# Will this change to a Trainium2 kernel pass its check?

The kernel runs 3 model parts in a row (switch, bloom560, glmedge) on the 8 cores of one Trainium2 chip. It is written with Tile and Bass and kept as a source tree under src/, which a build step joins into one file. The check builds it, runs it in the instruction-level simulator with the race detector on, and compares the outputs with a reference. The source before the change passes.

## The change

~~~diff
--- a/src/bloom560/sections.py
+++ b/src/bloom560/sections.py
@@ -60,9 +60,8 @@
         glm_load.load_down(k)
         nc.scalar.preload_act_table_set(LN_EXP)
         glm_mlp.fold(k, loaded, "gate", range(8))
-        glm_mlp.fold(k, loaded, "up", range(4))
         done = mlp.down(k, gelu, late)
         glm_front.scale(k, *glm_front.round_rows(k, done))
         finished(k, k.dve, "z4", "ps", "w3g")
-        glm_mlp.fold(k, loaded, "up", range(4, 8))
+        glm_mlp.fold(k, loaded, "up", range(8))
 
--- a/src/glmedge/mlp.py
+++ b/src/glmedge/mlp.py
@@ -18,19 +18,20 @@
         last = v.scalar_tensor_tensor(w[:, 0, t, :], w[:, 1, t, :], a.g3f[:, 1, t : t + 1], w[:, 0, t, :], op0=ALU.mult, op1=ALU.add)
     dve(last)
 def turn(k):
-    nc, a = k.nc, k.a
-    for odd, bank, eng, c, copy in ((0, 2, nc.vector, k.dve, nc.vector.tensor_copy), (1, 7, nc.scalar, k.act, nc.scalar.copy)):
+    nc, a, act = k.nc, k.a, k.act
+    for half, bank in enumerate((2, 7)):
         out = a.bank(bank, dtype=BF)[:, 0:512]
         for t in range(4):
-            last = nc.tensor.transpose(out[:, 128 * t : 128 * t + 128], a.x4n[:, 2 * t + odd :: KT], a.ident[:])
-        k.pe.wait(eng, k.pe(last))
-        c.wait(nc.tensor, c(copy(a.x4[:, odd::2, :], out.rearrange("p (k r) -> p k r", k=4))))
+            last = nc.tensor.transpose(out[:, 128 * t : 128 * t + 128], a.x4n[:, 4 * half + t :: KT], a.ident[:])
+        k.pe.wait(nc.scalar, k.pe(last))
+        copied = act(nc.scalar.copy(a.x4[:, 4 * half : 4 * half + 4, :], out.rearrange("p (k r) -> p k r", k=4)))
+    act.wait(nc.tensor, copied)
 def gate_up(k):
     nc, a, pe, v, s, dve, act = k.nc, k.a, k.pe, k.nc.vector, k.nc.scalar, k.dve, k.act
     hid = a.hid3[:].rearrange("p m t -> p (m t)")
     ticks = []
-    for first, n in ((0, 4), (4, 2)):
-        for i, w in enumerate((a.w3g, a.w3u)):
+    for i, w in enumerate((a.w3g, a.w3u)):
+        for first, n in ((0, 4), (4, 2)):
             for m in range(first, first + n):
                 out = a.bank(3 + 2 * i + first // 4)[:, 128 * (m % 4) : 128 * (m % 4) + 128]
                 for t in range(KT):
--- a/src/glmedge/sections.py
+++ b/src/glmedge/sections.py
@@ -6,10 +6,10 @@
         k, "glm_mlp",
         pe="ps w3g w3u x4n x4 own3 y1b hid3 wd3 zeros ident",
         act="ps zeros gate3 part3 x4",
-        dve="ps gate3 hid3 part3 x4",
+        dve="ps gate3 hid3 part3",
     ):
         k.nc.scalar.preload_act_table_set("silu_and_others")
-        touch(k, pe="w3g wd3 own3 y1b", act="gate3 part3", dve="x4 hid3")
+        touch(k, pe="w3g wd3 own3 y1b", act="x4 gate3 part3")
         warm(k, 3, 10)
         mlp.turn(k)
         warm(k, 3, 3)
~~~

## Review

The diff reorders mlp.turn, gate_up and the point where the up half of fold runs. In the whole of src/glmedge/mlp.py around its one hunk: which waits stand between fold, turn, gate_up and the activation, and which engine runs each instruction?

~~~text
$ cat -n src/glmedge/mlp.py | sed -n '1,80p'
1	from src.common.arena import BF
2	from src.common.kernel import ACTF, ALU
3	from src.glmedge.config import FT, KT
4	BANKS = (0, 1, 2, 7)
5	def fold(k, loaded, name, tiles):
6	    a, v, dve = k.a, k.nc.vector, k.dve
7	    if "g" in loaded:
8	        for ticket in loaded.pop("g"):
9	            v.wait_ge(*ticket)
10	        dve.wait(v, dve(v.tensor_copy(a.g3f[:], a.g3[:])))
11	    for ticket in loaded.pop(name, ()):
12	        v.wait_ge(*ticket)
13	    w = a.w3g if name == "gate" else a.w3u
14	    for t in tiles:
15	        last = v.tensor_scalar_mul(w[:, 0, t, :], w[:, 0, t, :], a.g3f[:, 0, t : t + 1])
16	    dve.wait(v, dve(last))
17	    for t in tiles:
18	        last = v.scalar_tensor_tensor(w[:, 0, t, :], w[:, 1, t, :], a.g3f[:, 1, t : t + 1], w[:, 0, t, :], op0=ALU.mult, op1=ALU.add)
19	    dve(last)
20	def turn(k):
21	    nc, a = k.nc, k.a
22	    for odd, bank, eng, c, copy in ((0, 2, nc.vector, k.dve, nc.vector.tensor_copy), (1, 7, nc.scalar, k.act, nc.scalar.copy)):
23	        out = a.bank(bank, dtype=BF)[:, 0:512]
24	        for t in range(4):
25	            last = nc.tensor.transpose(out[:, 128 * t : 128 * t + 128], a.x4n[:, 2 * t + odd :: KT], a.ident[:])
26	        k.pe.wait(eng, k.pe(last))
27	        c.wait(nc.tensor, c(copy(a.x4[:, odd::2, :], out.rearrange("p (k r) -> p k r", k=4))))
28	def gate_up(k):
29	    nc, a, pe, v, s, dve, act = k.nc, k.a, k.pe, k.nc.vector, k.nc.scalar, k.dve, k.act
30	    hid = a.hid3[:].rearrange("p m t -> p (m t)")
31	    ticks = []
32	    for first, n in ((0, 4), (4, 2)):
33	        for i, w in enumerate((a.w3g, a.w3u)):
34	            for m in range(first, first + n):
35	                out = a.bank(3 + 2 * i + first // 4)[:, 128 * (m % 4) : 128 * (m % 4) + 128]
36	                for t in range(KT):
37	                    last = nc.tensor.matmul(out, w[:, 0, t, 128 * m : 128 * m + 128], a.x4[:, t, :], start=t == 0, stop=t == KT - 1)
38	            tick = pe(last)
39	            pe.wait(v if i else s, tick)
40	            lo, hi = 128 * first, 128 * (first + n)
41	            if i == 0:
42	                gate = act(s.activation(a.gate3[:, lo:hi], a.bank(3 + first // 4)[:, 0 : hi - lo], ACTF.Silu))
43	            else:
44	                act.wait(v, gate)
45	                ticks.append(dve(v.tensor_tensor(hid[:, lo:hi], a.gate3[:, lo:hi], a.bank(5 + first // 4)[:, 0 : hi - lo], op=ALU.mult)))
46	    return ticks
47	def down(k, hid):
48	    nc, a, pe = k.nc, k.a, k.pe
49	    for n in range(4):
50	        last = nc.tensor.matmul(a.bank(BANKS[n]), a.own3[0:32, :], a.y1b[0:32, 512 * (n % 2) : 512 * (n % 2) + 512], start=True, stop=False)
51	    for n in range(4):
52	        for m in range(FT):
53	            k.dve.wait(nc.tensor, hid[m // 4])
54	            last = nc.tensor.matmul(a.bank(BANKS[n]), a.hid3[:, m, :], a.wd3[:, m, 512 * n : 512 * n + 512], start=False, stop=m == FT - 1)
55	        eng, c, copy = (nc.vector, k.dve, nc.vector.tensor_copy) if n % 2 else (nc.scalar, k.act, nc.scalar.copy)
56	        pe.wait(eng, pe(last))
57	        c(copy(a.part3[:, 512 * n : 512 * n + 512], a.bank(BANKS[n])))
58	def add_up(k):
59	    nc, a, pe = k.nc, k.a, k.pe
60	    for n in range(4):
61	        cols, out = slice(512 * n, 512 * n + 512), a.bank(BANKS[n])[0:16, :]
62	        tick = pe(nc.tensor.matmul(out, a.same16[:], a.parts3[:, cols], start=True, stop=True))
63	        eng, c, copy = (nc.vector, k.dve, nc.vector.tensor_copy) if n % 2 else (nc.scalar, k.act, nc.scalar.copy)
64	        pe.wait(eng, tick)
65	        c(copy(a.y2b[0:16, cols], out))
66	    return tick
~~~

mlp.py lines 5-19 show fold running on DVE with two passes per tile range and a dve self-wait between them; lines 32-45 show gate_up using banks 3 to 6. Those lines do not show what makes the PE wait for fold. Following the first hunk: what surrounds the fold calls in src/bloom560/sections.py?

~~~text
$ cat -n src/bloom560/sections.py | sed -n '1,70p'
1	from src.bloom560 import attention, front, load, mlp, outproj, prepare
2	from src.common.kernel import ACTF
3	from src.common.norm import LN_EXP
4	from src.common.order import finished, section
5	from src.common.warm import touch, warm
6	from src.glmedge import front as glm_front
7	from src.glmedge import load as glm_load
8	from src.glmedge import mlp as glm_mlp
9	from src.switch import combine
10	def begin(k):
11	    with section(
12	        k, "bloom_norm",
13	        pe="ps comb back_in ident z2 zeros",
14	        act="ps zeros y0b mv2 z2t",
15	        dve="y0b st2 mv2 z2 qa2 qb2 v2",
16	    ):
17	        touch(k, pe="comb", act="z2t", dve="y0b z2")
18	        k.act.wait(k.nc.scalar, k.act(k.nc.scalar.activation(k.a.y0b[:, 767:768], k.a.zeros[:, 0:1], ACTF.Copy)))
19	        front.norm(k, *combine.combine(k))
20	        finished(k, k.dve, "z2t", "ps")
21	        prepare.pad(k)
22	def attend(k):
23	    with section(
24	        k, "bloom_attention",
25	        pe="ps ident wqkv2 zall2_0 zall2_1 vt2 qa2 qb2 k2 p2 pt2 v2 nat2 zeros",
26	        act="ps zeros bias2 qa2 vt2 v2 s2 negm2 p2 pt2",
27	        dve="ps bias2 qb2 k2 alibi2 negm2 s2 pt2 rec2 nat2 mix2",
28	        pool="strip3",
29	    ):
30	        glm_front.constants(k)
31	        def loads():
32	            load.load_up(k, (2, 7))
33	            load.load_row_biases(k)
34	            load.load_down(k, range(4))
35	        touch(k, pe="wqkv2", act="qa2 vt2 v2 p2", dve="k2 qb2 s2 mix2")
36	        warm(k, 3, 16)
37	        attention.attention(k, loads)
38	def feed(k):
39	    nc = k.nc
40	    with section(
41	        k, "bloom_mlp",
42	        pe="ps zeros ones brow2 ident y0b got2 wo2 z3 h3t hid2 y1b " + " ".join(f"wd2_{i}" for i in range(8)),
43	        act="ps zeros mv2 shift2 z3 h3t gm2f bm2f hid2 cols r3",
44	        dve="st2 mv2 shift2 z3 h3t gm2f bm2f junk3 r3 strip3 g3 g3f w3u",
45	    ):
46	        gain = glm_load.load_gain(k)
47	        touch(k, pe="wo2 wu2_0 wu2_1 wu2_3 wu2_4 wu2_5 wu2_6 wd2_0 wd2_1", act="hid2", dve="z3 h3t")
48	        warm(k, 2, 12)
49	        ticks = outproj.project(k)
50	        k.pe.wait(nc.sync, ticks[0])
51	        late = load.load_down(k, range(4, 8))
52	        k.pe.wait(nc.sync, ticks[1])
53	        loaded = glm_load.load_gate_up(k) | {"g": gain}
54	        ready = outproj.norm(k, ticks)
55	        glm_front.own_rows(k)
56	        finished(k, k.dve, "own3")
57	        gelu = mlp.up(k, ready)
58	        finished(k, k.pe, *(f"wu2_{i}" for i in range(8)))
59	        k.pe.wait(nc.sync, k.pe.n)
60	        glm_load.load_down(k)
61	        nc.scalar.preload_act_table_set(LN_EXP)
62	        glm_mlp.fold(k, loaded, "gate", range(8))
63	        glm_mlp.fold(k, loaded, "up", range(4))
64	        done = mlp.down(k, gelu, late)
65	        glm_front.scale(k, *glm_front.round_rows(k, done))
66	        finished(k, k.dve, "z4", "ps", "w3g")
67	        glm_mlp.fold(k, loaded, "up", range(4, 8))
~~~

sections.py line 66 calls finished with k.dve for "z4", "ps" and "w3g" and line 67 folds up after it; the section's dve list at line 44 has w3u. Those lines do not show what finished, section and touch cover. The name's import on line 4 points to src/common/order.py: how does each tile's dependence get declared and counted?

~~~text
$ cat -n src/common/order.py | sed -n '1,60p'
1	from contextlib import contextmanager
2	class Counter:
3	    def __init__(self, tc, name, engine):
4	        self.sem, self.engine, self.n = tc.alloc_semaphore(name), engine, 0
5	        self.seen = {}
6	    def __call__(self, ins, by=1):
7	        ins.then_inc(self.sem, by)
8	        self.n += by
9	        return self.n
10	    def wait(self, engine, tick):
11	        if tick > self.seen.get(engine, 0):
12	            engine.wait_ge(self.sem, tick)
13	            self.seen[engine] = tick
14	    def reset(self):
15	        self.n, self.seen = 0, {}
16	def finished(k, counter, *names):
17	    k.early.setdefault((counter.sem, counter.n), []).extend(getattr(k.a, x)[:] for x in names)
18	@contextmanager
19	def section(k, name, **uses):
20	    counters = dict(pe=k.pe, act=k.act, dve=k.dve, pool=k.pool)
21	    for c in counters.values():
22	        c.reset()
23	    k.stream.reset()
24	    k.early, done = {}, {}
25	    with k.tc.tile_critical(name=name, done=done):
26	        yield
27	        for which, names in uses.items():
28	            c = counters[which]
29	            assert c.n, (name, which)
30	            done.setdefault((c.sem, c.n), []).extend(getattr(k.a, x)[:] for x in names.split())
31	        for key, tensors in (*k.early.items(), *k.stream.done.items()):
32	            done.setdefault(key, []).extend(tensors)
~~~

Open from the diff's glm_mlp hunk: what order do touch, warm, turn, gate_up and down take in src/glmedge/sections.py?

~~~text
$ cat -n src/glmedge/sections.py | sed -n '1,45p'
1	from src.common.order import section
2	from src.common.warm import touch, warm
3	from src.glmedge import mlp
4	def feed(k):
5	    with section(
6	        k, "glm_mlp",
7	        pe="ps w3g w3u x4n x4 own3 y1b hid3 wd3 zeros ident",
8	        act="ps zeros gate3 part3 x4",
9	        dve="ps gate3 hid3 part3 x4",
10	    ):
11	        k.nc.scalar.preload_act_table_set("silu_and_others")
12	        touch(k, pe="w3g wd3 own3 y1b", act="gate3 part3", dve="x4 hid3")
13	        warm(k, 3, 10)
14	        mlp.turn(k)
15	        warm(k, 3, 3)
16	        mlp.down(k, mlp.gate_up(k))
17	def finish(k):
18	    with section(k, "glm_sum", pe="ps same16 parts3 zeros", act="ps zeros y2b", dve="ps y2b"):
19	        touch(k, pe="same16", act="y2b")
20	        warm(k, 3, 12)
21	        k.pe.wait(k.nc.sync, mlp.add_up(k))
~~~

order.py lines 17-32 show finished and section recording a counter value per tile in done, and sections.py lines 6-16 show turn, gate_up and down in that order; neither shows which section first reads x4n, x4 or w3u, nor what touch emits. From those tile names in the diff: where is each placed, loaded, read and written in src?

~~~text
$ grep -rnE '\b(w3u|w3g|x4n|x4|g3f|g3|z4)\b|def (touch|warm)|tile_critical|y1b.*=|w3' src
src/bloom560/sections.py:44:        dve="st2 mv2 shift2 z3 h3t gm2f bm2f junk3 r3 strip3 g3 g3f w3u",
src/bloom560/sections.py:66:        finished(k, k.dve, "z4", "ps", "w3g")
src/bloom560/plan.py:17:    **stack(A0 + 38_944, ("y1b", [1024], BF), ("brow2", [2, 1024], BF), end=A0 + 45_088),
src/schedule.py:26:        exchange(k, [(a.x4n[:], a.z4[1:32:2, :])], repeat="R j f -> S (R j) f")
src/common/warm.py:2:def warm(k, bank, n):
src/common/warm.py:6:def touch(k, pe="", act="", dve="", bank=7):
src/common/order.py:25:    with k.tc.tile_critical(name=name, done=done):
src/glmedge/sections.py:7:        pe="ps w3g w3u x4n x4 own3 y1b hid3 wd3 zeros ident",
src/glmedge/sections.py:8:        act="ps zeros gate3 part3 x4",
src/glmedge/sections.py:9:        dve="ps gate3 hid3 part3 x4",
src/glmedge/sections.py:12:        touch(k, pe="w3g wd3 own3 y1b", act="gate3 part3", dve="x4 hid3")
src/glmedge/mlp.py:10:        dve.wait(v, dve(v.tensor_copy(a.g3f[:], a.g3[:])))
src/glmedge/mlp.py:13:    w = a.w3g if name == "gate" else a.w3u
src/glmedge/mlp.py:15:        last = v.tensor_scalar_mul(w[:, 0, t, :], w[:, 0, t, :], a.g3f[:, 0, t : t + 1])
src/glmedge/mlp.py:18:        last = v.scalar_tensor_tensor(w[:, 0, t, :], w[:, 1, t, :], a.g3f[:, 1, t : t + 1], w[:, 0, t, :], op0=ALU.mult, op1=ALU.add)
src/glmedge/mlp.py:25:            last = nc.tensor.transpose(out[:, 128 * t : 128 * t + 128], a.x4n[:, 2 * t + odd :: KT], a.ident[:])
src/glmedge/mlp.py:27:        c.wait(nc.tensor, c(copy(a.x4[:, odd::2, :], out.rearrange("p (k r) -> p k r", k=4))))
src/glmedge/mlp.py:33:        for i, w in enumerate((a.w3g, a.w3u)):
src/glmedge/mlp.py:37:                    last = nc.tensor.matmul(out, w[:, 0, t, 128 * m : 128 * m + 128], a.x4[:, t, :], start=t == 0, stop=t == KT - 1)
src/glmedge/mlp.py:50:        last = nc.tensor.matmul(a.bank(BANKS[n]), a.own3[0:32, :], a.y1b[0:32, 512 * (n % 2) : 512 * (n % 2) + 512], start=True, stop=False)
src/glmedge/front.py:32:    k.dve(k.nc.vector.tensor_scalar_mul(k.a.z4[0:32, :], k.a.y1b[0:32, :], k.a.r3[0:32, 0:1]))
src/glmedge/plan.py:3:    **stack(WO2, ("w3g", [2, 8, 768], BF), ("w3u", [2, 8, 768], BF), end=A0 + 22_016),
src/glmedge/plan.py:6:    **stack(A0 + 22_016, ("z4", [1024], BF)),
src/glmedge/plan.py:8:    **stack(A0 + 30_208, ("hid3", [6, 128], BF), ("gate3", [768], F32), ("x4", [8, 128], BF), ("junk3", [512], BF), end=A0 + 38_400),
src/glmedge/plan.py:9:    **stack(A0 + 45_088, ("x4n", [1024], BF)),
src/glmedge/plan.py:12:        ("own3", [128], BF), ("r3", [2], F32), ("g3", [2, 8], BF), ("g3f", [2, 8], F32),
src/glmedge/load.py:3:    return [st.load(a.g3, a.g3[:, h, :], g[1024 * h : 1024 * h + 1024].rearrange("(p k) -> p k", p=128)) for h in range(2)]
src/glmedge/load.py:6:    for name, tile in (("gate", a.w3g), ("up", a.w3u)):
~~~

The grep placed w3g and w3u from WO2 to A0+22016 (glmedge/plan.py line 3), x4 between A0+30208 and A0+38400 (line 8), and touch in src/common/warm.py line 6. The diff moves x4 from touch's dve list to its act list: what instruction and wait does touch emit per engine?

~~~text
$ cat -n src/common/warm.py | sed -n '1,40p'
1	from src.common.kernel import ACTF
2	def warm(k, bank, n):
3	    out = k.a.bank(bank) if isinstance(bank, int) else bank
4	    for _ in range(n):
5	        k.nc.tensor.matmul(out, k.a.zeros[:, 0:128], k.a.zeros[:], start=True, stop=True)
6	def touch(k, pe="", act="", dve="", bank=7):
7	    nc, column = k.nc, k.a.first_column
8	    for name in pe.split():
9	        nc.tensor.matmul(k.a.bank(bank)[0:1, 0:1], column(name), k.a.zeros[:, 0:1], start=True, stop=True)
10	    for names, eng, c in ((act, nc.scalar, k.act), (dve, nc.vector, k.dve)):
11	        for name in names.split():
12	            last = eng.activation(column(name), k.a.zeros[:, 0:1], ACTF.Copy) if eng is nc.scalar else eng.memset(column(name), 0.0)
13	        if names:
14	            c.wait(eng, c(last))
~~~

warm.py lines 6-14 show touch writing one column of each tile named for ACT or DVE, after which that engine waits on its own counter; for a PE name a matmul reads the column, with no wait after it. After the diff, x4 gets its first write of the section from ACT. It shows no byte ranges. The grep listed bloom560/plan.py line 17 and glmedge/plan.py lines 3, 6, 8, 9 and 12: which bloom tiles share bytes with w3u, w3g, z4 and x4?

~~~text
$ cat -n src/bloom560/plan.py | sed -n '1,50p'
1	from src.common.arena import A0, BF, F32, W0, WD2, WO2, WQ2, WU2, stack
2	PLAN = {
3	    **{f"wd2_{c}": (WD2 + 8192 * c, [4, 1024], BF) for c in range(8)},
4	    **{f"wu2_{c}": (WU2 + 8192 * c, [4096], BF) for c in range(8)},
5	    **stack(WO2, ("wo2", [8, 1024], BF)),
6	    **stack(WQ2, ("wraw2", [3, 6, 128], BF), ("wqkv2", [6, 3, 128], BF), end=A0),
7	    **stack(WU2 + 16_384, ("wext2", [3, 6, 128], BF), end=WU2 + 21_504),
8	    **stack(W0 + 40_960, ("s2", [2, 1024], F32), ("p2", [2, 1024], BF), ("pt2", [2, 1024], BF), end=W0 + 57_344),
9	    **stack(W0 + 57_344, ("alibi2", [2, 1024], F32), end=WU2),
10	    **stack(
11	        A0,
12	        ("y0b", [768], BF), ("z2", [768], BF), ("z2t", [2, 6, 64], BF), ("qa2", [1024], BF), ("qb2", [1024], BF), ("k2", [1024], BF),
13	        ("vt2", [1024], BF), ("v2", [8, 2, 65], BF), ("nat2", [4, 64], BF), end=A0 + 22_016,
14	    ),
15	    **stack(A0 + 22_016, ("zall2_0", [8, 6, 64], BF), ("zall2_1", [8, 6, 64], BF), ("mix2", [8, 128], BF), ("got2", [8, 128], BF)),
16	    **stack(A0 + 22_016, ("hid2", [32, 128], BF), ("h3t", [8, 128], BF), ("z3", [1024], BF)),
17	    **stack(A0 + 38_944, ("y1b", [1024], BF), ("brow2", [2, 1024], BF), end=A0 + 45_088),
18	    **stack(
19	        A0 + 47_136,
20	        ("slope2", [2], BF), ("ga2", [6], BF), ("ba2", [6], BF), ("gx2", [6], BF), ("bx2", [6], BF), ("ga2f", [6], F32), ("gx2f", [6], F32),
21	        ("gm2", [8], BF), ("bm2", [8], BF), ("gm2f", [8], F32), ("bm2f", [8], F32), ("negm2", [16], F32), ("rec2", [8], F32), ("bias2", [4], F32), ("st2", [4, 6], F32), ("mv2", [2], F32), ("shift2", [1], F32), end=A0 + 48_160,
22	    ),
23	}
~~~

bloom560/plan.py lines 10-16 place z3, h3t and hid2 from A0+22016 and y0b to nat2 between A0 and A0+22016, so w3u, whose stack may reach up to A0+22016, likely shares bytes with y0b to nat2. glmedge/load.py line 6 names w3u. Following the tickets that fold pops: which lines in src define the stream's load, its semaphores and its reset?

~~~text
$ grep -rnE 'class Stream|class .*:|def load|alloc_semaphore|then_inc|wait_ge|k\.stream|st\.load|\.done|WO2|A0 =' src
src/bloom560/sections.py:31:        def loads():
src/bloom560/mlp.py:31:                nc.tensor.wait_ge(*late[m // 4])
src/bloom560/plan.py:1:from src.common.arena import A0, BF, F32, W0, WD2, WO2, WQ2, WU2, stack
src/bloom560/plan.py:5:    **stack(WO2, ("wo2", [8, 1024], BF)),
src/bloom560/attention.py:3:class Attention(Units):
src/bloom560/load.py:3:def load_qkv(k, zeros):
src/bloom560/load.py:4:    st, a, ins = k.stream, k.a, k.ins
src/bloom560/load.py:8:        st.load(a.wraw2, a.wraw2[:, i, :, :], w[0:768, :].rearrange("(p k) c -> p k c", p=128))
src/bloom560/load.py:9:        st.load(a.wext2, a.wext2[0:42, i, :, :], w[768:1020, :].rearrange("(p k) c -> p k c", p=42))
src/bloom560/load.py:10:        st.load(a.wext2, a.wext2[42:43, i, 0:4, :], w[1020:1024, :].rearrange("(p k) c -> p k c", p=1))
src/bloom560/load.py:13:        st.load(ext, ext[42:43, 0:4], ins[name][1020:1024].rearrange("(p k) -> p k", p=1))
src/bloom560/load.py:14:def load_vectors(k):
src/bloom560/load.py:15:    st, a, ins = k.stream, k.a, k.ins
src/bloom560/load.py:20:    st.load(a.slope2, a.slope2[:], src(ins["bloom560_slope"], 0, (0, 128), (1, 2)))
src/bloom560/load.py:21:def load_out_projection(k):
src/bloom560/load.py:24:        k.stream.load(k.a.wo2, k.a.wo2[:, i : i + 4, :], w[:, i : i + 4, :])
src/bloom560/load.py:25:def load_up(k, chunks):
src/bloom560/load.py:29:        k.stream.load(tile, tile[:], w[:, c, :])
src/bloom560/load.py:30:def load_down(k, chunks):
src/bloom560/load.py:33:    return {c: k.stream.load(tile, tile[:], w[c, :, :, :]) for c, tile in tiles.items()}
src/bloom560/load.py:34:def load_row_biases(k):
src/bloom560/load.py:36:        k.stream.load(k.a.brow2, k.a.brow2[0:1, i, :], k.ins[f"bloom560_{name}"][:].unsqueeze(0))
src/bloom560/qkv.py:5:class Projection:
src/switch/sections.py:45:        nc.vector.wait_ge(*got_c)
src/switch/sections.py:78:        nc.vector.wait_ge(*got_m)
src/switch/route.py:5:def load_gates(k):
src/switch/route.py:6:    g, st, a = k.ins["switch_gates"], k.stream, k.a
src/switch/route.py:8:        st.load(a.gall, a.gall[32 * b : 32 * b + 32, :, :], src(g, 2048 * b, (8, 32), (256, 8), (1, 8)))
src/switch/route.py:9:    st.load(a.gown, a.gown[:], src(g, k.pid_s * 256, (2048, 4), (8, 32), (1, 8)))
src/switch/front.py:6:def load_x(k, half):
src/switch/front.py:9:        ticket = k.stream.load(k.a.x1all, k.a.x1all[:, 4 * half + i : 4 * half + i + 2, :], x[:, i : i + 2, :])
src/switch/front.py:14:    nc.tensor.wait_ge(*got[i])
src/switch/front.py:27:    eng.wait_ge(*got[i])
src/switch/attention.py:3:class Attention(Units):
src/switch/attention.py:29:        k.nc.vector.wait_ge(*ticket)
src/switch/load.py:4:def load_bias(k):
src/switch/load.py:5:    st, a, pb = k.stream, k.a, k.ins["switch_pos_bias"]
src/switch/load.py:7:        st.load(a.bias_a, a.bias_a[:], src(pb, k.half_s * (2 * 2047), (1, 128), (1, 1920))),
src/switch/load.py:8:        st.load(a.bias_b, a.bias_b[:], src(pb, 2047 + 512 - k.half_s * 512, (1, 128), (1, 1408))),
src/switch/load.py:10:def load_out_projection(k):
(85 lines in all)
~~~

The list reached 40 of 85 lines and did not show the stream class or glmedge/load.py; bloom560/mlp.py line 31 waits on late tickets on the PE. Open hazards: up-load tickets popped later, w3u released late, x4 touched on ACT. Following k.stream from order.py lines 23 and 31: how does a load in src/common pick a semaphore and a count?

~~~text
$ grep -rnE '[Ss]tream|sems?\b|semaphore|then_inc|def (load|reset)|self\.(n|done|at|i|count|queue|engine)|dma_start|return .*(sem|ticket|,)' src/common
src/common/norm.py:8:        return nc.scalar.activation(junk, x, ACTF.Square, scale=n**-0.5, accum_out=out)
src/common/arena.py:30:        return column[:, 0:1]
src/common/stream.py:2:class Stream:
src/common/stream.py:4:        self.queue = tc.nc.sync
src/common/stream.py:5:        self.ring = [tc.alloc_semaphore(f"load{i}") for i in range(RING)]
src/common/stream.py:6:        self.next, self.counts, self.done = 0, [0] * RING, {}
src/common/stream.py:7:    def reset(self):
src/common/stream.py:8:        self.counts, self.done = [0] * RING, {}
src/common/stream.py:9:    def load(self, tensor, out, in_):
src/common/stream.py:10:        i = self.next
src/common/stream.py:11:        self.next = (i + 1) % RING
src/common/stream.py:12:        sem = self.ring[i]
src/common/stream.py:13:        if self.counts[i]:
src/common/stream.py:14:            self.queue.wait_ge(sem, self.counts[i])
src/common/stream.py:15:        self.queue.dma_start(out=out, in_=in_).then_inc(sem, 16)
src/common/stream.py:16:        self.counts[i] += 16
src/common/stream.py:17:        self.done.setdefault((sem, self.counts[i]), []).append(tensor[:])
src/common/stream.py:18:        return sem, self.counts[i]
src/common/stream.py:20:    for sem, count in tickets:
src/common/stream.py:21:        engine.wait_ge(sem, count)
src/common/order.py:4:        self.sem, self.engine, self.n = tc.alloc_semaphore(name), engine, 0
src/common/order.py:7:        ins.then_inc(self.sem, by)
src/common/order.py:8:        self.n += by
src/common/order.py:9:        return self.n
src/common/order.py:12:            engine.wait_ge(self.sem, tick)
src/common/order.py:14:    def reset(self):
src/common/order.py:15:        self.n, self.seen = 0, {}
src/common/order.py:17:    k.early.setdefault((counter.sem, counter.n), []).extend(getattr(k.a, x)[:] for x in names)
src/common/order.py:23:    k.stream.reset()
src/common/order.py:30:            done.setdefault((c.sem, c.n), []).extend(getattr(k.a, x)[:] for x in names.split())
src/common/order.py:31:        for key, tensors in (*k.early.items(), *k.stream.done.items()):
src/common/constants.py:21:        return g.affine_select(out=tile[:], in_=tile[:], pattern=pattern, compare_op=compare, fill=fill, base=base, channel_multiplier=step)
src/common/constants.py:37:    return ident, early, late
src/common/constants.py:44:    return dve(v.tensor_scalar(a.row16[:, 1:2], a.row16[:, 0:1], 16.0, None, op0=ALU.add))
src/common/columns.py:9:    return k.stream.load(tile, tile[0:rows, 0:n], vec[first : first + rows * n].rearrange("(p c) -> p c", c=n))
src/common/columns.py:10:def load_turned(k):
src/common/columns.py:12:    return [k.stream.load(rows, rows[AT[name] : AT[name] + n, :], k.ins[name][:].rearrange("(c p) -> c p", p=128)) for name, n in TURNED]
src/common/columns.py:14:    return k.nc.tensor.transpose(out.bitcast(BF)[:, 0:NT], k.a.vrows[0:NT, :], k.a.ident[0:NT, 0:NT])
src/common/columns.py:16:    return a.cols[:, AT[name] + i : AT[name] + i + 1]
src/common/exchange.py:6:    with k.tc.collective(replica_groups=CORES, shared_outs=[out for out, _ in parts], sems=len(parts) + 1) as cc:
(63 lines in all)
~~~

stream.py lines 9-18 show the queue waiting for a ring semaphore's earlier count, if it has one, before the next load that adds 16; the ticket names the count after that load, and fold's wait_ge waits for it wherever the ticket is popped. Of glmedge/load.py only lines 3 and 6 were printed. Following sections.py lines 62-65 from the first hunk: do the DVE instructions of bloom560 mlp.down touch anything that only the dropped up wait or fold ordered?

~~~text
$ cat -n src/bloom560/mlp.py | sed -n '1,60p'
1	from src.bloom560.config import FT, KT
2	from src.bloom560.outproj import HALVES, row_bias
3	from src.common.columns import turned
4	from src.common.kernel import ACTF
5	def up(k, ready):
6	    nc, a, pe, act, s = k.nc, k.a, k.pe, k.act, k.nc.scalar
7	    ticks = []
8	    for g in range(FT // 4):
9	        bank = a.bank(3 + g % 4)
10	        if g >= 4:
11	            act.wait(nc.tensor, ticks[g - 4])
12	        for m in range(4 * g, 4 * g + 4):
13	            for t in range(KT):
14	                if g == 0:
15	                    ready[t][0].wait(nc.tensor, ready[t][1])
16	                w = getattr(a, f"wu2_{t}")
17	                last = nc.tensor.matmul(bank[:, 128 * (m % 4) : 128 * (m % 4) + 128], w[:, 128 * m : 128 * m + 128], a.h3t[:, t, :], start=t == 0, stop=t == KT - 1)
18	        pe.wait(s, pe(last))
19	        for m in range(4 * g, 4 * g + 4):
20	            last = s.activation(a.hid2[:, m, :], bank[:, 128 * (m % 4) : 128 * (m % 4) + 128], ACTF.Gelu_apprx_tanh, bias=turned(a, "bloom560_b_up", m))
21	        ticks.append(act(last))
22	    return ticks
23	def down(k, ticks, late):
24	    nc, a = k.nc, k.a
25	    done = []
26	    for lo, hi in HALVES:
27	        row_bias(k, 1, lo)
28	        for m in range(FT):
29	            k.act.wait(nc.tensor, ticks[m // 4])
30	            if lo == 0 and m % 4 == 0 and m // 4 in late:
31	                nc.tensor.wait_ge(*late[m // 4])
32	            w = getattr(a, f"wd2_{m // 4}")
33	            last = nc.tensor.matmul(a.ps[:, lo:hi], a.hid2[:, m, :], w[:, m % 4, lo:hi], start=False, stop=m == FT - 1, skip_group_check=True)
34	        done.append(k.pe(last))
35	    return done
~~~

bloom560/mlp.py lines 23-35 hold PE instructions and no DVE one, so the moved fold crosses nothing there; the ticks returned are k.pe counts. sections.py line 65 passes them to round_rows. The grep showed z4 written at glmedge/front.py line 32: which waits do round_rows and scale place before their DVE reads and writes?

~~~text
$ cat -n src/glmedge/front.py | sed -n '1,45p'
1	import concourse.bass as bass
2	from src.common.kernel import ACTF, ALU
3	from src.common.order import finished
4	from src.common.norm import mean_square
5	from src.bloom560.outproj import HALVES
6	from src.glmedge.config import EPS, R
7	def constants(k):
8	    a, g, pool = k.a, k.nc.gpsimd, k.pool
9	    pool.wait(g, pool(g.memset(a.strip3[:], 0.0)))
10	    pool(g.affine_select(out=a.strip3[:], in_=a.strip3[:], pattern=[[-2, 240]], compare_op=ALU.not_equal, fill=1.0, base=223, channel_multiplier=1))
11	def own_rows(k):
12	    return k.dve(k.nc.vector.tensor_copy(k.a.own3[:], k.a.strip3[:, bass.ds(112 - k.pid * 16, 128)]))
13	def round_rows(k, done):
14	    nc, a, pe, v, s, dve, act = k.nc, k.a, k.pe, k.nc.vector, k.nc.scalar, k.dve, k.act
15	    (lo, mid), (_, hi) = HALVES
16	    pe.wait(v, done[0])
17	    one = dve(v.tensor_copy(a.y1b[:, lo:mid], a.ps[:, lo:mid]))
18	    finished(k, dve, "y1b")
19	    dve.wait(v, one)
20	    dve(mean_square(nc, v, a.junk3[:], a.y1b[:, lo:mid], R, a.r3[:, 0:1]))
21	    pe.wait(s, done[1])
22	    two = act(s.copy(a.y1b[:, mid:hi], a.ps[:, mid:hi]))
23	    finished(k, act, "y1b")
24	    act.wait(v, two)
25	    dve.wait(v, dve.n)
26	    dve.wait(v, dve(mean_square(nc, v, a.junk3[:], a.y1b[:, mid:hi], R, a.r3[:, 1:2])))
27	    dve.wait(s, dve(v.tensor_scalar(a.r3[:, 0:1], a.r3[:, 0:1], a.r3[:, 1:2], EPS, op0=ALU.add, op1=ALU.add)))
28	    act.wait(s, act(s.activation(a.r3[:, 0:1], a.r3[:, 0:1], ACTF.Ln)))
29	    return two, act(s.activation(a.r3[:, 0:1], a.r3[:, 0:1], ACTF.Exp, scale=-0.5))
30	def scale(k, two, rstd):
31	    k.act.wait(k.nc.vector, rstd)
32	    k.dve(k.nc.vector.tensor_scalar_mul(k.a.z4[0:32, :], k.a.y1b[0:32, :], k.a.r3[0:32, 0:1]))
~~~

front.py lines 16-32 show round_rows and scale placing their own waits (pe at 16 and 21, act at 24, 28 and 31, dve at 19 and 25-27), none on the up load. Still undecided is how Tile turns done from order.py lines 25-32 into waits for w3u and x4. From tile_critical in order.py line 25: do the docs say where a later section's engines wait and when semaphores are cleared?

~~~text
$ grep -rnE 'tile_critical|critical section|done=|first (instruction|access|use)|semaphores? (is|are) (reset|cleared|freed)' docs
(library or docs, not printed)
~~~

The docs grep pointed to programming-models/02-tile.md, lines 118 to 161: Tile adds no waits between the instructions of a body, values in done= start from zero at each entry, and a tile listed under more than one key counts as done once each of those values is reached. Where each engine waits with done= was not shown. glmedge/load.py and src/schedule.py were not read beyond the lines that the grep printed. Does the changed kernel pass the check with turn on ACT, gate before up, and one late up fold?

## Verdict

1. The change folds up once, after finished; turn copies contiguous halves on ACT alone; gate_up runs both gate groups before up.
2. Fold: the up tickets are popped at the later call (mlp.py 11-12). Each names the count after its load (stream.py 15-18), and fold's wait_ge waits for it. Between old and new place, bloom560/mlp.py 23-35 is PE work and front.py 13-32 places its own pe, act and dve waits. The w3g key at line 66 follows the gate fold's increment; w3u is keyed to the final DVE count (sections.py 44, order.py 30).
3. Turn: before, DVE and ACT each waited for PE and PE for both. Now ACT waits per half, and PE waits for the second copy's count, which in-order ACT reaches after the first. Thus banks 2 and 7 are read before down overwrites them. Slice 4*half+t lands in x4 row 4*half+t, so values hold.
4. x4: touch on ACT precedes the copies and waits on ACT (warm.py 10-14). PE and ACT keys list x4; DVE no longer uses it in mlp.py.
5. gate_up: banks 3, 4 and 5, 6 stay distinct; gate is the second Silu's count, covering both halves; ticks keep their order for hid[m // 4].
6. Weightiest risk: PE reading w3u before the later fold ends. Tile's exact wait placement was unread and stays open, but the final DVE key still names w3u, so it likely holds.

Forecast: passes.

## The check

~~~text
tile_stack_switch_bloom560_glmedge.py: 40 modules, 1547 lines
Relative error of output 0 in the simulator: 4.050e-03
Relative error of output 1 in the simulator: 6.743e-03
Relative error of output 2 in the simulator: 7.995e-03
1 passed
~~~

## What the pass rests on

The run answered that the changed kernel passes, with errors of 4.050e-03, 6.743e-03 and 7.995e-03. Safety rests most on act.wait(nc.tensor, copied) in turn, now the one wait between both ACT copies and the PE's x4 reads in the lines read of mlp.py. How does the simulator's source describe RaceCondition and the conflicting-read check?

~~~text
$ grep -rnE 'RaceCondition|potentially conflicting|race_detect|uninitialized' lib/concourse
(library or docs, not printed)
~~~

The grep pointed to race_detector.pyi lines 41-54, which name RaceCondition and five subclasses, and to bass_interp.py line 684, which tests an error for RaceCondition; those lines did not show whether the read check or the race detector speaks first. The patch takes away the PE's wait on ACT at the end of turn. Does the check then stop on the x4 reads in gate_up?

The wait act.wait(nc.tensor, copied) at the end of turn holds the PE until ACT has copied both transposed halves from banks 2 and 7 into x4. Section bodies are raw, so Tile adds no wait between the instructions of one body. Without it, gate_up's PE matmuls read x4 with nothing ordering them after the ACT copies, and down's matmuls may overwrite banks 2 and 7 before ACT reads them. The race detector should report x4, written by ACT and read by the PE; if the read comes first in time, the read check may likely speak instead.

~~~diff
--- a/src/glmedge/mlp.py
+++ b/src/glmedge/mlp.py
@@ -25,7 +25,6 @@
             last = nc.tensor.transpose(out[:, 128 * t : 128 * t + 128], a.x4n[:, 4 * half + t :: KT], a.ident[:])
         k.pe.wait(nc.scalar, k.pe(last))
         copied = act(nc.scalar.copy(a.x4[:, 4 * half : 4 * half + 4, :], out.rearrange("p (k r) -> p k r", k=4)))
-    act.wait(nc.tensor, copied)
 def gate_up(k):
     nc, a, pe, v, s, dve, act = k.nc, k.a, k.pe, k.nc.vector, k.nc.scalar, k.dve, k.act
     hid = a.hid3[:].rearrange("p m t -> p (m t)")
~~~

The build should succeed, and the run should fail with a data race: likely RaceCondition on x4, between an ACT copy in turn and a PE matmul of gate_up that reads it.

~~~text
tile_stack_switch_bloom560_glmedge.py: 40 modules, 1546 lines
E   concourse.bass_interp.WorkerRaceCondition: Worker process crashed during simulation: 1 (exit code 1), 2 (exit code 1), 3 (exit code 1), 4 (exit code 1), 5 (exit code 1), 6 (exit code 1), 7 (exit code 1), 8 (exit code 1)
E   Worker 1 raised bass_rust.RaceCondition: Single-core race (core 0)
E   READ(timed_kernel/x4_249) without proper synchronization with prior op WRITE(timed_kernel/x4_249) which is Activation instruction #172, but this READ is only synchronized with Activation instructions through #171.
E   Prior Instruction I-3518 : ACT Activation wait:S[DMAHW1_88]>=96 out=[dt.bfloat16@timed_kernel/x4_249_set:[[1024, 128], [1, 1]]] in=[dt.bfloat16@timed_kernel/zeros_105_set:[[512, 128], [1, 1]], 0, 1, 0] func=ActivationFunctionType.Copy  layer=timed_kernel
E   Current Instruction I-3547 :  PE Matmult wait:S[collective_2_88]>=32 out=[dt.float32@ps_set+1536:[[4096, 128], [1, 128]]] in=[dt.bfloat16@timed_kernel/x4_249_set:[[1024, 128], [1, 128]], dt.bfloat16@timed_kernel/w3g_238_set:[[12288, 128], [1, 128]]] start_tensor_calc=True stop_tensor_calc=False tile_size=(128, 128) tile_position=(0, 0)  layer=timed_kernel
E   Prior WRITE AP: PhysicalAccessPattern(ap=[[1024, 128], [1, 1]], offset=0, dtype=dt.bfloat16, dynamic_ap_info=None, memref='timed_kernel/x4_249', memsetref='timed_kernel/x4_249_set', shape_register=None, bass_ap=None)
E   Current READ AP: PhysicalAccessPattern(ap=[[1024, 128], [1, 128]], offset=0, dtype=dt.bfloat16, dynamic_ap_info=None, memref='timed_kernel/x4_249', memsetref='timed_kernel/x4_249_set', shape_register=None, bass_ap=None)
E   Shadow view of prior WRITE:1794
E   Shadow view of current READ:1315
E   Prior Instruction Traceback:
E     File "test_sim_stack_switch_bloom560_glmedge.py", line 1161, in test_tile_stack_switch_bloom560_glmedge
E       _rtest()
E     File "test_sim_stack_switch_bloom560_glmedge.py", line 867, in test_tile_stack_switch_bloom560_glmedge
E       _ret = tile_stack_switch_bloom560_glmedge_kernel(tc, ins, outs)
E     File "src/main.py:29, in tile_stack_switch_bloom560_glmedge_kernel
E       schedule__run(k)
E     File "src/schedule.py:29, in schedule__run
E       glmedge_sections__feed(k)
E     File "src/glmedge/sections.py:12, in glmedge_sections__feed
E       common_warm__touch(k, pe="w3g wd3 own3 y1b", act="x4 gate3 part3")
E     File "src/common/warm.py:12, in common_warm__touch
E       last = eng.activation(column(name), k.a.zeros[:, 0:1], common_kernel__ACTF.Copy) if eng is nc.scalar else eng.memset(column(name), 0.0)
E   Current Instruction Traceback:
E     File "test_sim_stack_switch_bloom560_glmedge.py", line 1161, in test_tile_stack_switch_bloom560_glmedge
E       _rtest()
E     File "test_sim_stack_switch_bloom560_glmedge.py", line 867, in test_tile_stack_switch_bloom560_glmedge
E       _ret = tile_stack_switch_bloom560_glmedge_kernel(tc, ins, outs)
E     File "src/main.py:29, in tile_stack_switch_bloom560_glmedge_kernel
E       schedule__run(k)
E     File "src/schedule.py:29, in schedule__run
E       glmedge_sections__feed(k)
E     File "src/glmedge/sections.py:16, in glmedge_sections__feed
E       glmedge_mlp__down(k, glmedge_mlp__gate_up(k))
E     File "src/glmedge/mlp.py:37, in glmedge_mlp__gate_up
E       last = nc.tensor.matmul(out, w[:, 0, t, 128 * m : 128 * m + 128], a.x4[:, t, :], start=t == 0, stop=t == glmedge_config__KT - 1)
E   caused by RuntimeError: in instruction I-3547: OpDebugInfo(OpDebugInfoData { op_name: None, tensorizer_id: None, filename: Some("tile_stack_switch_bloom560_glmedge.py"), lineno: Some(800), bass_funcname: Some("glmedge_mlp__gate_up"), kernel_name: Some("test_tile_stack_switch_bloom560_glmedge:timed_kernel"), 
E   (The other workers' errors are in this exception's `raised`, and on stderr.)
1 failed
~~~

## Why

In src/glmedge/mlp.py, turn now puts both x4 copies on ACT, and act.wait(nc.tensor, copied) holds the PE until the second copy's count before gate_up reads x4. The changed kernel passed. With that line removed, worker 1 raised RaceCondition on x4: a PE matmul at line 37 read it, synchronized with ACT only through instruction #171. The runs do not isolate the copies, the later up fold, the gate-before-up order or the touch move.

The try had forecast an ACT copy in turn as the other side; the reported write, #172, is touch's ACT activation at src/common/warm.py line 12, which the copied count follows on ACT.

In these versions, gate_up's x4 reads held where turn made the PE wait on the counter of each engine copying into x4, and raced where the ACT wait was removed.

Read before the verdict: src/glmedge/mlp.py:1-80, src/bloom560/sections.py:1-70, src/common/order.py:1-60, src/glmedge/sections.py:1-45, src/common/warm.py:1-40, src/bloom560/plan.py:1-50, src/bloom560/mlp.py:1-60, src/glmedge/front.py:1-45.
